# Will this change to a Trainium2 kernel pass its check?

The kernel runs 3 model parts in a row (gptneo, yuan, nllbd) on the 8 cores of one Trainium2 chip. It is written with Tile and Bass and kept as a source tree under src/, which a build step joins into one file. The check builds it, runs it in the instruction-level simulator with the race detector on, and compares the outputs with a reference. The source before the change passes.

## The change

~~~diff
--- a/src/common/layout.py
+++ b/src/common/layout.py
@@ -19,15 +19,16 @@
     "qk_cos": (114 * K, 2 * K, "qkv", "rope"),
     "qk_sin": (116 * K, 2 * K, "qkv", "rope"),
     "qk_rot": (118 * K, 2 * K, "qkv", "rope"),
-    **{f"k_raw{i}": (152 * K + 8 * K * i, 8 * K, "load", "keys1") for i in range(3)},
-    **{f"k_raw{i}": (56 * K - 8 * K * (i - 3), 8 * K, "keys0", "keys2") for i in range(3, 8)},
+    **{f"k_raw{i}": (152 * K + 8 * K * i, 8 * K, "load", "keys0") for i in range(3)},
+    **{f"k_raw{i}": (56 * K - 8 * K * (i - 3), 8 * K, "keys0", "keys1") for i in (3, 4)},
+    **{f"k_raw{i}": (152 * K + 8 * K * (i - 5), 8 * K, "sum0", "keys2") for i in (5, 6, 7)},
     **{f"k_t{i}": (64 * K + 8 * K * i, 8 * K, "keys0" if i < 5 else "keys2", "keys2") for i in range(8)},
     "s_t": (112 * K, 1 * K, "probs", "probs"),
     "p": (113 * K, 1 * K, "probs", "probs"),
-    "spread": (160 * K, 4 * K, "keys2", "probs"),
-    "p_blk": (164 * K, 4 * K, "probs", "values"),
-    "zeros": (159 * K, 1 * K, "keys2", "final"),
-    **{f"v_raw{i}": (8 * K * i, 8 * K, "qkv" if i < 3 else "probs", "values") for i in range(8)},
+    "spread": (148 * K, 4 * K, "rope", "probs"),
+    "p_blk": (118 * K, 4 * K, "probs", "values"),
+    "zeros": (205 * K + 512, 1 * K, "load", "final"),
+    **{f"v_raw{i}": (8 * K * i, 8 * K, "qkv", "values") for i in range(8)},
     "w_o": (128 * K, 8 * K, "keys2", "sum1"),
     "mix_t": (125 * K + 512, 512, "values", "part"),
     "yo_part0": (32 * K, 2 * K, "part", "sum1"),
@@ -41,7 +42,7 @@
     "mem_t": (118 * K, 6 * K, "memory", "ln2"),
     "kc_t": (124 * K, 768, "cross", "cross"),
     "vc": (124 * K + 768, 768, "cross", "crossmix"),
-    "rows3": (152 * K, 6 * K, "keys2", "final"),
+    "rows3": (152 * K, 6 * K, "probs", "final"),
     "xn3": (0, 2 * K, "self", "mlp"),
     "h3": (2 * K, 2 * K, "self", "mlp"),
     "q3_t": (4 * K, 256, "self", "cross"),
@@ -57,13 +58,13 @@
     "res_b": (16 * K, 2 * K, "mlp", "mlp"),
     "x_blk": (203 * K, 512, "load", "sum0"),
     "y0_blk": (203 * K + 512, 512, "sum0", "qkv"),
-    "y0_own": (203 * K, 512, "qkv", "selfmix"),
+    "y0_own": (203 * K, 512, "qkv", "crossmix"),
     "y1_blk0": (204 * K, 256, "sum1", "sum1"),
-    "y1_blk1": (204 * K + 256, 256, "sum1", "self"),
-    "v_new": (205 * K + 512, 1 * K, "qkv", "probs"),
+    "y1_blk1": (204 * K + 256, 256, "sum1", "crossmix"),
+    "v_new": (206 * K + 512, 1 * K, "qkv", "probs"),
     "q_bf": (123 * K, 512, "qkv", "rope"),
     "q_t": (204 * K + 512, 512, "qkv", "keys2"),
-    "pv_new": (124 * K, 512, "probs", "values"),
+    "pv_new": (122 * K, 512, "probs", "values"),
     "dot_junk": (123 * K + 512, 512, "qkv", "rope"),
     "stat": (205 * K, 256, "load", "final"),
     "rx_gptneo_parts": (176 * K, 4 * K, "load", "final"),
@@ -92,8 +93,8 @@
     "vec_rows1": (122 * K + 512, 256, "load", "load"),
     "gains_b": (122 * K + 768, 96, "load", "load"),
     "trig_b": (123 * K, 256, "load", "load"),
-    "vec_rows3": (158 * K, 256, "keys2", "probs"),
-    "gains3_b": (158 * K + 256, 96, "keys2", "probs"),
+    "vec_rows3": (158 * K, 256, "probs", "probs"),
+    "gains3_b": (158 * K + 256, 96, "probs", "probs"),
 }
 BANKS = {
     "vec_t1": (2, 1, "load", "load"),
@@ -136,28 +137,28 @@
     "s3_1": (0, 1, "selfmix", "selfmix"),
     "p3_t": (1, 1, "selfmix", "selfmix"),
     "mix3": (2, 1, "selfmix", "selfmix"),
-    "y1b": (3, 1, "selfmix", "selfmix"),
+    "y1b": (4, 1, "crossmix", "crossmix"),
     "c_t0": (0, 1, "cross", "cross"),
     "c_t1": (1, 1, "cross", "cross"),
     "cq": (3, 1, "cross", "cross"),
     "cs_0": (0, 1, "crossmix", "crossmix"),
-    "cs_1": (4, 1, "cross", "crossmix"),
+    "cs_1": (1, 1, "crossmix", "crossmix"),
     "cp_t": (5, 1, "crossmix", "crossmix"),
     "cmix": (3, 1, "crossmix", "crossmix"),
-    "m_t0": (1, 1, "mlp", "mlp"),
+    "m_t0": (0, 1, "mlp", "mlp"),
     "m_t1": (2, 1, "mlp", "mlp"),
     "hid3_0": (3, 1, "mlp", "mlp"),
     "hid3_1": (4, 1, "mlp", "mlp"),
     "part3_0": (5, 1, "mlp", "mlp"),
-    "part3_1": (0, 1, "mlp", "mlp"),
+    "part3_1": (1, 1, "mlp", "mlp"),
     "blk3": (1, 1, "final", "final"),
+    "warm_qkv": (1, 1, "keys1", "keys1"),
     "warm_v": (1, 1, "values", "values"),
     "warm_part": (1, 1, "part", "part"),
     "warm_ln1": (5, 1, "ln1", "ln1"),
     "warm_soft": (4, 1, "selfmix", "selfmix"),
     "warm_mix": (5, 1, "selfmix", "selfmix"),
     "warm_csoft": (2, 1, "crossmix", "crossmix"),
-    "warm_cmix": (1, 1, "crossmix", "crossmix"),
     "warm_ln3": (3, 1, "ln3", "ln3"),
     "warm_last": (2, 1, "final", "final"),
 }
--- a/src/nllbd/weights.py
+++ b/src/nllbd/weights.py
@@ -22,13 +22,12 @@
     _attention(env, "w_q", "w_k", "w_v")
 def second(env, arrived):
     env.stream.hold(arrived)
-    env.w_o3 = _full(env, "w_o", "w_o3")
     env.mem = env.sbuf("mem", [P, RT, D])
     env.stream.load(env.mem, env.ins["nllbd_mem"][:, :].rearrange("(r p) d -> p r d", p=P))
-    _attention(env, "w_cq")
+    env.w_o3 = _full(env, "w_o", "w_o3")
+    _attention(env, "w_ck", "w_cv", "w_cq")
 def third(env, arrived):
     env.stream.hold(arrived)
-    _attention(env, "w_ck", "w_cv")
     env.w_co3 = _full(env, "w_co", "w_co3")
     env.w_up3 = env.sbuf("w_up3", [P, KT, HID])
     env.stream.load(env.w_up3, _rows(env, "w_up"))
--- a/src/schedule.py
+++ b/src/schedule.py
@@ -15,39 +15,37 @@
         qkv.loads(env)
         consts.own_columns(env, k)
         consts.build(env, k)
+        prepare(env, k)
         h = prologue.norm(env, k)
         k.vecs1.finish(k)
         consts.trig(env, k)
         hid = up.run(env, k, h)
         part = down.run(env, hid)
-        for c in range(3, 8):
+        for c in (3, 4):
             cache.load(c)
         parts = combine.send(env, xch, part)
         for c in range(3):
             cache.turn(c)
+        for c in (5, 6, 7):
+            cache.load(c)
         y0 = combine.total(env, k, xch, parts)
-        cache.turn(3)
+        for c in (3, 4, 5):
+            cache.turn(c)
+        for c in range(6):
+            vals.load(c)
+        warm(env, k, "warm_qkv", 8)
         q = qkv.run(env, k, y0)
-        for c in range(3):
-            vals.load(c)
         outproj.own_columns(env, y0)
         probs.prepare(env, k)
-        prepare(env, k)
-        cache.turn(4)
+        outproj.loads(env)
+        for c in (6, 7):
+            vals.load(c)
+            cache.turn(c)
+        env.stream.store(env.outs[0][:, :], y0[:].rearrange("p r f -> p (r f)"))
+        s_t = scores.begin(env)
+        for c in range(8):
+            scores.chunk(env, q, cache, s_t, c)
         nllbd_weights.small(env, k)
-        s_t = scores.begin(env)
-        for c in range(4):
-            scores.chunk(env, q, cache, s_t, c)
-        for c in range(5, 8):
-            cache.turn(c)
-            scores.chunk(env, q, cache, s_t, c - 1)
-        scores.chunk(env, q, cache, s_t, 7)
-        for c in range(3, 6):
-            vals.load(c)
-        outproj.loads(env)
-        for c in range(6, 8):
-            vals.load(c)
-        env.stream.store(env.outs[0][:, :], y0[:].rearrange("p r f -> p (r f)"))
         p = probs.run(env, k, q, s_t)
         k.gains3.finish()
         k.vecs3.finish(k)
@@ -55,25 +53,25 @@
         mix = vals.run(p)
         sent0 = outproj.partial(env, xch, mix, 0)
         part1 = outproj.partial_sums(env, mix, 1)
-        warm(env, k, "warm_part", 8)
+        warm(env, k, "warm_part", 12)
         y1 = outproj.total(env, k, xch, sent0, 0)
         sent1 = outproj.send(xch, part1, 1)
         nllbd_weights.second(env, y1)
-        warm(env, k, "warm_ln1", 26)
+        warm(env, k, "warm_ln1", 22)
         res, heads = selfattn.run(env, k, xch, y1)
         mem = memory.turn(env, k)
+        warm(env, k, "warm_mix", 6)
         nllbd_weights.third(env, heads)
-        y1b = outproj.total(env, k, xch, sent1, 1)
-        warm(env, k, "warm_mix", 4)
         selfattn.finish(env, k, res, heads)
         memory.keys_values(env, k, mem)
         heads = cross.run(env, k, xch, res, mem)
+        y1b = outproj.total(env, k, xch, sent1, 1)
         for i, y in enumerate((y1, y1b)):
             env.stream.store(env.outs[1][:, i * 1024 : (i + 1) * 1024], y[:].rearrange("p r f -> p (r f)"))
-        warm(env, k, "warm_cmix", 10)
+        warm(env, k, "warm_csoft", 12)
         cross.finish(env, k, res, heads)
         warm(env, k, "warm_ln3", 9)
         part = mlp.run(env, k, res)
-        warm(env, k, "warm_last", 10)
+        warm(env, k, "warm_last", 13)
         final.run(env, k, xch, part)
 
--- a/src/yuan/values.py
+++ b/src/yuan/values.py
@@ -25,7 +25,7 @@
                         mix[:, i, :, :].rearrange("p a h -> p (a h)"), self.raw[c][:, i % CHUNK, u, :],
                         p.blk[:, u, i, :], start=False, stop=u == U - 1, skip_group_check=True,
                     )
-            if c > 2:
+            if 2 < c < CHUNKS - 1:
                 warm(self.env, self.k, "warm_v", 5)
         mix_t = self.env.sbuf("mix_t", [P, HEADS, P])
         nc.vector.tensor_copy(out=mix_t[:], in_=by_head)
~~~

## Review

The change moves SBUF offsets and lifetimes, PSUM banks, and the order of loads, turns and warm calls. Which tiles lie at which bytes, and for which phases, in the layout table before the change?

~~~text
$ cat -n src/common/layout.py | sed -n '1,80p'
1	K = 1024
2	STAGES = (
3	    "load", "norm", "up", "down", "keys0", "sum0", "keys1", "qkv", "rope", "keys2", "probs", "values", "part", "sum1",
4	    "ln1", "self", "selfmix", "memory", "ln2", "cross", "crossmix", "ln3", "mlp", "final",
5	)
6	BUFFERS = {
7	    **{f"g_up{i}": (8 * K * i, 8 * K, "load", "up") for i in range(4)},
8	    **{f"g_down{i}": (32 * K + 8 * K * i, 8 * K, "load", "down") for i in range(4)},
9	    "x0": (104 * K, 2 * K, "load", "norm"),
10	    "x1": (106 * K, 2 * K, "load", "norm"),
11	    "xn": (108 * K, 4 * K, "norm", "norm"),
12	    "h": (112 * K, 4 * K, "norm", "up"),
13	    "hid": (116 * K, 2 * K, "up", "down"),
14	    "part": (118 * K, 4 * K, "down", "sum0"),
15	    **{f"w_{n}": (128 * K + 8 * K * i, 8 * K, "load", "qkv") for i, n in enumerate("qkv")},
16	    "y0_t": (104 * K, 4 * K, "qkv", "qkv"),
17	    "sq_junk": (108 * K, 4 * K, "qkv", "qkv"),
18	    "qk_s": (112 * K, 2 * K, "qkv", "rope"),
19	    "qk_cos": (114 * K, 2 * K, "qkv", "rope"),
20	    "qk_sin": (116 * K, 2 * K, "qkv", "rope"),
21	    "qk_rot": (118 * K, 2 * K, "qkv", "rope"),
22	    **{f"k_raw{i}": (152 * K + 8 * K * i, 8 * K, "load", "keys1") for i in range(3)},
23	    **{f"k_raw{i}": (56 * K - 8 * K * (i - 3), 8 * K, "keys0", "keys2") for i in range(3, 8)},
24	    **{f"k_t{i}": (64 * K + 8 * K * i, 8 * K, "keys0" if i < 5 else "keys2", "keys2") for i in range(8)},
25	    "s_t": (112 * K, 1 * K, "probs", "probs"),
26	    "p": (113 * K, 1 * K, "probs", "probs"),
27	    "spread": (160 * K, 4 * K, "keys2", "probs"),
28	    "p_blk": (164 * K, 4 * K, "probs", "values"),
29	    "zeros": (159 * K, 1 * K, "keys2", "final"),
30	    **{f"v_raw{i}": (8 * K * i, 8 * K, "qkv" if i < 3 else "probs", "values") for i in range(8)},
31	    "w_o": (128 * K, 8 * K, "keys2", "sum1"),
32	    "mix_t": (125 * K + 512, 512, "values", "part"),
33	    "yo_part0": (32 * K, 2 * K, "part", "sum1"),
34	    "yo_part1": (34 * K, 2 * K, "part", "sum1"),
35	    "w_o3": (64 * K, 16 * K, "part", "selfmix"),
36	    "w_co3": (80 * K, 16 * K, "part", "crossmix"),
37	    "w_up3": (96 * K, 8 * K, "part", "mlp"),
38	    "w_down3": (104 * K, 8 * K, "part", "mlp"),
39	    **{f"w_att3_{i}": (136 * K + 2 * K * i, 2 * K, "values", "cross") for i in range(6)},
40	    "mem": (112 * K, 6 * K, "sum1", "memory"),
41	    "mem_t": (118 * K, 6 * K, "memory", "ln2"),
42	    "kc_t": (124 * K, 768, "cross", "cross"),
43	    "vc": (124 * K + 768, 768, "cross", "crossmix"),
44	    "rows3": (152 * K, 6 * K, "keys2", "final"),
45	    "xn3": (0, 2 * K, "self", "mlp"),
46	    "h3": (2 * K, 2 * K, "self", "mlp"),
47	    "q3_t": (4 * K, 256, "self", "cross"),
48	    "k3_t": (4 * K + 256, 256, "self", "self"),
49	    "v3": (4 * K + 512, 256, "self", "selfmix"),
50	    "mix3": (4 * K + 768, 256, "selfmix", "crossmix"),
51	    "p3": (5 * K, 3 * K, "self", "crossmix"),
52	    "pn3": (8 * K, 1536, "self", "crossmix"),
53	    "pt3": (10 * K, 1536, "selfmix", "crossmix"),
54	    "hid3": (12 * K, 1 * K, "mlp", "mlp"),
55	    "part3": (13 * K, 2 * K, "mlp", "final"),
56	    "blk3": (15 * K, 256, "final", "final"),
57	    "res_b": (16 * K, 2 * K, "mlp", "mlp"),
58	    "x_blk": (203 * K, 512, "load", "sum0"),
59	    "y0_blk": (203 * K + 512, 512, "sum0", "qkv"),
60	    "y0_own": (203 * K, 512, "qkv", "selfmix"),
61	    "y1_blk0": (204 * K, 256, "sum1", "sum1"),
62	    "y1_blk1": (204 * K + 256, 256, "sum1", "self"),
63	    "v_new": (205 * K + 512, 1 * K, "qkv", "probs"),
64	    "q_bf": (123 * K, 512, "qkv", "rope"),
65	    "q_t": (204 * K + 512, 512, "qkv", "keys2"),
66	    "pv_new": (124 * K, 512, "probs", "values"),
67	    "dot_junk": (123 * K + 512, 512, "qkv", "rope"),
68	    "stat": (205 * K, 256, "load", "final"),
69	    "rx_gptneo_parts": (176 * K, 4 * K, "load", "final"),
70	    "rx_gptneo_y": (180 * K, 4 * K, "load", "final"),
71	    "rx_yuan_parts0": (184 * K, 2 * K, "load", "final"),
72	    "rx_yuan_y0": (186 * K, 2 * K, "load", "final"),
73	    "rx_yuan_parts1": (188 * K, 2 * K, "load", "final"),
74	    "rx_yuan_y1": (190 * K, 2 * K, "load", "final"),
75	    "rx_nllbd_self": (192 * K, 2 * K, "load", "final"),
76	    "rx_nllbd_cross": (194 * K, 2 * K, "load", "final"),
77	    "rx_nllbd_parts": (196 * K, 2 * K, "load", "final"),
78	    "rx_nllbd_y": (198 * K, 2 * K, "load", "final"),
79	    "ident": (200 * K, 256, "load", "final"),
80	    "ident_f": (200 * K + 256, 512, "load", "final"),
~~~

The table lists offsets and stages: k_t5, k_t6 and k_t7 start at 104, 112 and 120 KiB from keys2, and y0_t starts at 104 KiB in qkv. Its users are not yet known. Where does src/ refer to BUFFERS, BANKS and STAGES?

~~~text
$ grep -rnE 'BUFFERS|BANKS|STAGES|layout|def warm|import_module' src
src/common/warm.py:6:def warm(env, k, bank, n):
src/common/arena.py:1:from src.common.layout import BANKS, BUFFERS, STAGES
src/common/arena.py:5:    order = {s: i for i, s in enumerate(STAGES)}
src/common/arena.py:6:    rows = [("sbuf", n, *r) for n, r in BUFFERS.items()] + [("psum", n, *r) for n, r in BANKS.items()]
src/common/arena.py:19:        at, size = BUFFERS[name][:2]
src/common/arena.py:26:        bank = BANKS[name][0]
src/common/layout.py:2:STAGES = (
src/common/layout.py:6:BUFFERS = {
src/common/layout.py:98:BANKS = {
src/common/exchange.py:2:BUFFERS = {
src/common/exchange.py:20:        self.rx = {n: self.env.sbuf("rx_" + n, s, BF16) for n, s in BUFFERS.items()}
~~~

The grep pointed to src/common/arena.py as the user of the tables. How does it check the stages, and does a tile take its bytes from raw addresses or from pools?

~~~text
$ cat -n src/common/arena.py | sed -n '1,60p'
1	from src.common.layout import BANKS, BUFFERS, STAGES
2	BANK = 2048
3	SIZE = {"float32": 4, "bfloat16": 2}
4	def check():
5	    order = {s: i for i, s in enumerate(STAGES)}
6	    rows = [("sbuf", n, *r) for n, r in BUFFERS.items()] + [("psum", n, *r) for n, r in BANKS.items()]
7	    for i, (kind, name, at, size, first, last) in enumerate(rows):
8	        assert order[first] <= order[last], name
9	        for kind2, name2, at2, size2, first2, last2 in rows[:i]:
10	            bytes_meet = kind == kind2 and at < at2 + size2 and at2 < at + size
11	            lives_meet = order[first] <= order[last2] and order[first2] <= order[last]
12	            assert not (bytes_meet and lives_meet), f"{name} and {name2} share {kind} bytes while both live"
13	class Arena:
14	    def __init__(self, tc, stack):
15	        check()
16	        self._sbuf = stack.enter_context(tc.sbuf_pool(name="arena", bufs=1))
17	        self._psum = stack.enter_context(tc.psum_pool(name="banks", bufs=1))
18	    def sbuf(self, name, shape, dtype):
19	        at, size = BUFFERS[name][:2]
20	        need = SIZE[dtype.name] if hasattr(dtype, "name") else 4
21	        for n in shape[1:]:
22	            need *= n
23	        assert need <= size, f"{name} needs {need} bytes, the plan has {size}"
24	        return self._sbuf.tile(list(shape), dtype, name=name, tag=name, offset=at)
25	    def psum(self, name, shape, dtype):
26	        bank = BANKS[name][0]
27	        return self._psum.tile(list(shape), dtype, name=name, tag=name, offset=bank * BANK)
~~~

The change reorders the calls in the schedule. What is the whole order of calls before the change?

~~~text
$ cat -n src/schedule.py | sed -n '1,80p'
1	from src.common import consts, exchange
2	from src.common.warm import prepare, warm
3	from src.gptneo import combine, down, prologue, up
4	from src.nllbd import cross, final, memory, mlp, selfattn
5	from src.nllbd import weights as nllbd_weights
6	from src.yuan import keys, outproj, probs, qkv, scores, values
7	def run(env):
8	    with env.tc.manual_schedule(), exchange.Exchange(env) as xch:
9	        k = consts.loads(env)
10	        cache = keys.Keys(env, k)
11	        vals = values.Values(env, k)
12	        prologue.loads(env)
13	        for c in range(3):
14	            cache.load(c)
15	        qkv.loads(env)
16	        consts.own_columns(env, k)
17	        consts.build(env, k)
18	        h = prologue.norm(env, k)
19	        k.vecs1.finish(k)
20	        consts.trig(env, k)
21	        hid = up.run(env, k, h)
22	        part = down.run(env, hid)
23	        for c in range(3, 8):
24	            cache.load(c)
25	        parts = combine.send(env, xch, part)
26	        for c in range(3):
27	            cache.turn(c)
28	        y0 = combine.total(env, k, xch, parts)
29	        cache.turn(3)
30	        q = qkv.run(env, k, y0)
31	        for c in range(3):
32	            vals.load(c)
33	        outproj.own_columns(env, y0)
34	        probs.prepare(env, k)
35	        prepare(env, k)
36	        cache.turn(4)
37	        nllbd_weights.small(env, k)
38	        s_t = scores.begin(env)
39	        for c in range(4):
40	            scores.chunk(env, q, cache, s_t, c)
41	        for c in range(5, 8):
42	            cache.turn(c)
43	            scores.chunk(env, q, cache, s_t, c - 1)
44	        scores.chunk(env, q, cache, s_t, 7)
45	        for c in range(3, 6):
46	            vals.load(c)
47	        outproj.loads(env)
48	        for c in range(6, 8):
49	            vals.load(c)
50	        env.stream.store(env.outs[0][:, :], y0[:].rearrange("p r f -> p (r f)"))
51	        p = probs.run(env, k, q, s_t)
52	        k.gains3.finish()
53	        k.vecs3.finish(k)
54	        nllbd_weights.first(env)
55	        mix = vals.run(p)
56	        sent0 = outproj.partial(env, xch, mix, 0)
57	        part1 = outproj.partial_sums(env, mix, 1)
58	        warm(env, k, "warm_part", 8)
59	        y1 = outproj.total(env, k, xch, sent0, 0)
60	        sent1 = outproj.send(xch, part1, 1)
61	        nllbd_weights.second(env, y1)
62	        warm(env, k, "warm_ln1", 26)
63	        res, heads = selfattn.run(env, k, xch, y1)
64	        mem = memory.turn(env, k)
65	        nllbd_weights.third(env, heads)
66	        y1b = outproj.total(env, k, xch, sent1, 1)
67	        warm(env, k, "warm_mix", 4)
68	        selfattn.finish(env, k, res, heads)
69	        memory.keys_values(env, k, mem)
70	        heads = cross.run(env, k, xch, res, mem)
71	        for i, y in enumerate((y1, y1b)):
72	            env.stream.store(env.outs[1][:, i * 1024 : (i + 1) * 1024], y[:].rearrange("p r f -> p (r f)"))
73	        warm(env, k, "warm_cmix", 10)
74	        cross.finish(env, k, res, heads)
75	        warm(env, k, "warm_ln3", 9)
76	        part = mlp.run(env, k, res)
77	        warm(env, k, "warm_last", 10)
78	        final.run(env, k, xch, part)
~~~

The arena takes fixed offsets from one SBUF and one PSUM pool, and its assertion compares stages declared by hand; run opens a manual_schedule. Fixed offsets can put two tiles on the same bytes. The docs may describe how placed tiles are released. Which pages speak of manual_schedule or tile offset?

~~~text
$ grep -rnE 'manual_schedule|offset|overlap' docs
(library or docs, not printed)
~~~

The docs grep pointed to docs/trainium-docs/programming-models/02-tile.md, line 29 and a section on tile offsets. What does that section say about waits between tiles on the same bytes?

~~~text
$ grep -rnE 'Tile offsets|offset=|same bytes|earlier tile|manual_schedule|deadlock|release' docs/trainium-docs/programming-models/02-tile.md
(library or docs, not printed)
~~~

The docs section said that Tile makes the first write of a placed tile wait for the last use of tiles written earlier on its bytes. The change puts cache.turn(5) ahead of qkv.run; which tiles do load and turn allocate and write?

~~~text
$ cat -n src/yuan/keys.py | sed -n '1,50p'
1	from src.common.env import BF16, P
2	from src.common.turn import copy
3	from src.yuan.config import CHUNK, CHUNKS, E, G, SUB, U
4	ENGINES = (0, 1, 0, 0, 1, 0, 1, 0)
5	def groups_of(cache):
6	    return cache[:, :, :, :].rearrange("b k s e -> (b k s e)").rearrange("(i p x) -> p i x", p=P, x=U * E)
7	class Keys:
8	    def __init__(self, env, k):
9	        self.env, self.k = env, k
10	        self.src = groups_of(env.ins["yuan_k_past"])
11	        self.raw, self.k_t = {}, []
12	    def load(self, c):
13	        raw = self.raw[c] = self.env.sbuf(f"k_raw{c}", [P, CHUNK, U, E])
14	        self.env.stream.load(raw, self.src[:, c * CHUNK : (c + 1) * CHUNK, :], raw[:].rearrange("p i u e -> p i (u e)"))
15	    def turn(self, c):
16	        nc, raw = self.env.nc, self.raw[c]
17	        self.k_t.append(self.env.sbuf(f"k_t{c}", [P, CHUNK, G, P]))
18	        for i in range(CHUNK):
19	            turn = c * CHUNK + i
20	            bank = self.env.psum(f"k_t{turn % 4}", [P, G, U, SUB], BF16)
21	            for u in range(U):
22	                nc.tensor.transpose(bank[:, :, u, :], raw[:, i, u, :], self.k.ident[:])
23	            copy(self.env, ENGINES[turn % 8], self.k_t[c][:, i, :, :], bank[:].rearrange("p g u s -> p g (u s)"))
~~~

y0_t at 104 KiB and sq_junk at 108 KiB belong to stage qkv in the table. Which lines of qkv allocate and use them?

~~~text
$ cat -n src/yuan/qkv.py | sed -n '1,70p'
1	from src.common.env import ACT, ALU, BF16, F32, P
2	from src.common.norm import rms_scale
3	from src.common.stream import LONGEST
4	from src.common.turn import turn_columns
5	from src.yuan.config import D, EPS, HEADS, KT, SCALE
6	class Query:
7	    pass
8	def loads(env):
9	    env.w_qkv = []
10	    for n in "qkv":
11	        w = env.sbuf("w_" + n, [P, KT, 256])
12	        env.stream.load(w, env.ins["yuan_w_" + n][:, :].rearrange("(p j) n -> p j n", p=P), longest=LONGEST)
13	        env.w_qkv.append(w)
14	def run(env, k, y0):
15	    nc = env.nc
16	    flat = y0[:].rearrange("p r f -> p (r f)")
17	    junk = env.sbuf("sq_junk", [P, D])
18	    rstd, rstd_q = rms_scale(env, k.stat, junk[:], flat, D, EPS, SCALE)
19	    h = env.sbuf("y0_t", [P, KT, P])
20	    turn_columns(env, k, h, flat, ("h_t0", "h_t1"), k.gains["yuan_g_a"])
21	    qk, v = env.psum("qk", [P, 512]), env.psum("v", [P, 256])
22	    for j in range(KT):
23	        for acc, w in zip((qk[:, 0:256], qk[:, 256:512], v[:]), env.w_qkv):
24	            first = j == 0 and w is not env.w_qkv[1]
25	            nc.tensor.matmul(acc, h[:, j, :], w[:, j, :], start=first, stop=j == KT - 1, skip_group_check=True)
26	    out = Query()
27	    s = env.sbuf("qk_s", [P, 4, 2, 64], F32)
28	    s_flat = s[:].rearrange("p h c e -> p (h c e)")
29	    nc.scalar.activation(out=s_flat[:, 0:256], in_=qk[:, 0:256], func=ACT.Copy, scale=rstd_q)
30	    nc.scalar.activation(out=s_flat[:, 256:512], in_=qk[:, 256:512], func=ACT.Copy, scale=rstd)
31	    out.v = env.sbuf("v_new", [P, HEADS, P], F32)
32	    nc.vector.tensor_scalar(
33	        out=out.v[:].rearrange("p h e -> p (h e)"), in0=v[:], scalar1=rstd, scalar2=None, op0=ALU.mult
34	    )
35	    rot = _turn(env, k, s)
36	    q = env.sbuf("q_bf", [P, HEADS, P])
37	    nc.vector.tensor_copy(out=q[:], in_=rot[:, 0:2, :])
38	    turned = env.psum("q_t", [P, HEADS, P], BF16)
39	    for head in range(HEADS):
40	        nc.tensor.transpose(turned[:, head, :], q[:, head, :], k.ident[:])
41	    out.q_t = env.sbuf("q_t", [P, HEADS, P])
42	    nc.vector.tensor_copy(out=out.q_t[:], in_=turned[:])
43	    out.s_new = k.stat[:, 32:34]
44	    dots = env.sbuf("dot_junk", [P, P], F32)
45	    for head in range(HEADS):
46	        nc.vector.tensor_tensor_reduce(
47	            out=dots[:], in0=rot[:, head, :], in1=rot[:, 2 + head, :], scale=1.0, scalar=0.0, op0=ALU.mult, op1=ALU.add,
48	            accum_out=k.stat[:, 32 + head : 33 + head],
49	        )
50	    return out
51	def _turn(env, k, s):
52	    nc = env.nc
53	    cos, sin = env.sbuf("qk_cos", [P, 4, 2, 64], F32), env.sbuf("qk_sin", [P, 4, 2, 64], F32)
54	    for i, t in enumerate((cos, sin)):
55	        trig = k.trig[:, i, :].unsqueeze(1).to_broadcast([P, 8, 64])
56	        nc.vector.tensor_tensor(
57	            out=t[:].rearrange("p h c e -> p (h c) e"), in0=s[:].rearrange("p h c e -> p (h c) e"), in1=trig, op=ALU.mult
58	        )
59	    rot = env.sbuf("qk_rot", [P, 4, P], F32)
60	    nc.vector.tensor_tensor(out=rot[:, :, 0:64], in0=cos[:, :, 0, :], in1=sin[:, :, 1, :], op=ALU.subtract)
61	    nc.vector.tensor_tensor(out=rot[:, :, 64:128], in0=cos[:, :, 1, :], in1=sin[:, :, 0, :], op=ALU.add)
62	    return rot
~~~

scores.chunk is called for all eight chunks after qkv.run in the changed schedule. Which tiles does scores.chunk read, and when does it read the k_t tile of a chunk?

~~~text
$ cat -n src/yuan/scores.py | sed -n '1,40p'
1	from src.common.env import P
2	from src.yuan.config import CHUNK, G, HEADS, SEQS
3	def begin(env):
4	    return env.psum("s_t", [P, HEADS, P])
5	def chunk(env, q, keys, s_t, c):
6	    for i in range(CHUNK):
7	        for g in range(G):
8	            b, head = SEQS * (c * CHUNK + i) + g // HEADS, g % HEADS
9	            env.nc.tensor.matmul(
10	                s_t[:, head, b : b + 1], keys.k_t[c][:, i, g, :], q.q_t[:, head, b : b + 1], start=True, stop=True
11	            )
~~~

In keys.py line 17 turn allocates k_t5 (104 KiB), in qkv.py lines 17 to 20 sq_junk and y0_t follow, and scores.py line 10 reads k_t[c] later. qkv.py line 18 passes sq_junk at 108 KiB to rms_scale, imported from src/common/norm.py. Which engine writes the junk output there?

~~~text
$ cat -n src/common/norm.py | sed -n '1,50p'
1	from src.common.env import ACT, ALU, AXIS, F32
2	def inverse_root(env, stat, x):
3	    env.nc.gpsimd.tensor_tensor(out=x, in0=x, in1=stat[:, 63:64], op=ALU.pow)
4	def layer_stats(env, stat, chunks, eps):
5	    nc, n = env.nc, len(chunks)
6	    parts = stat[:, 0 : 6 * n].rearrange("p (n s) -> p n s", s=6)
7	    for i, chunk in enumerate(chunks):
8	        nc.vector.bn_stats(out=parts[:, i, :], in_=chunk)
9	    mv = stat[:, 24:26]
10	    nc.vector.bn_aggr(out=mv, in_=parts)
11	    mean, rstd, shift = stat[:, 24:25], stat[:, 26:27], stat[:, 27:28]
12	    nc.vector.tensor_scalar(out=rstd, in0=stat[:, 25:26], scalar1=eps, scalar2=None, op0=ALU.add)
13	    inverse_root(env, stat, rstd)
14	    nc.vector.tensor_scalar(out=shift, in0=mean, scalar1=rstd, scalar2=-1.0, op0=ALU.mult, op1=ALU.mult)
15	    return mean, rstd, shift
16	def normalize(env, out, chunks, mean, rstd, shift):
17	    nc, at = env.nc, 0
18	    for i, chunk in enumerate(chunks):
19	        n = chunk.shape[1]
20	        if i % 2 == 0:
21	            nc.vector.tensor_scalar(
22	                out=out[:, at : at + n], in0=chunk, scalar1=mean, scalar2=rstd, op0=ALU.subtract, op1=ALU.mult
23	            )
24	        else:
25	            nc.scalar.activation(out=out[:, at : at + n], in_=chunk, func=ACT.Identity, bias=shift, scale=rstd)
26	        at += n
27	def rms_scale(env, stat, junk, x, width, eps, factor):
28	    nc = env.nc
29	    total, rstd, scaled = stat[:, 28:29], stat[:, 29:30], stat[:, 30:31]
30	    nc.scalar.activation(out=junk, in_=x, func=ACT.Square, accum_out=total)
31	    nc.vector.tensor_scalar(out=rstd, in0=total, scalar1=1.0 / width, scalar2=eps, op0=ALU.mult, op1=ALU.add)
32	    inverse_root(env, stat, rstd)
33	    nc.vector.tensor_scalar(out=scaled, in0=rstd, scalar1=factor, scalar2=None, op0=ALU.mult)
34	    return rstd, scaled
~~~

v_new would end at 206.5 + 1 = 207.5 KiB and zeros at 206.5 KiB per partition, and the top address is still open. What do the Tile and chip pages say of the SBUF capacity per partition on Trainium2 and of the bytes a kernel may use?

~~~text
$ grep -rnE '(192|207|208|20[0-9](\.[0-9]+)?) ?(KiB|KB)|212[,0-9]{3,4}|21[0-9]{4} bytes' docs/trainium-docs
(library or docs, not printed)
~~~

01-sbuf.md line 288 puts the usable size near 207.87 KiB, above v_new's end at 207.5 KiB. The change also moves the second outproj.total behind cross.run; both take xch, the Exchange of schedule.py line 8. Which semaphores and waits does src/common/exchange.py give its buffers?

~~~text
$ cat -n src/common/exchange.py | sed -n '1,60p'
1	from src.common.env import BF16, CORES, P
2	BUFFERS = {
3	    "gptneo_parts": [P, CORES, 2 * P],
4	    "gptneo_y": [P, CORES, 2 * P],
5	    "yuan_parts0": [P, CORES, P],
6	    "yuan_y0": [P, CORES, P],
7	    "yuan_parts1": [P, CORES, P],
8	    "yuan_y1": [P, CORES, P],
9	    "nllbd_self": [P, CORES, P],
10	    "nllbd_cross": [P, CORES, P],
11	    "nllbd_parts": [P, CORES, P],
12	    "nllbd_y": [P, CORES, P],
13	}
14	GATHER = "R p f -> S p R f"
15	SCATTER = "R p (S f) -> S p R f"
16	class Exchange:
17	    def __init__(self, env):
18	        self.env = env
19	    def __enter__(self):
20	        self.rx = {n: self.env.sbuf("rx_" + n, s, BF16) for n, s in BUFFERS.items()}
21	        self.cm = self.env.tc.collective(
22	            replica_groups=[list(range(CORES))], shared_outs=[t[:] for t in self.rx.values()], sems=len(self.rx)
23	        )
24	        self.cc = self.cm.__enter__()
25	        self.sem = dict(zip(self.rx, self.cc.sems))
26	        return self
27	    def __exit__(self, *exc):
28	        return self.cm.__exit__(*exc)
29	    def _send(self, name, src, **how):
30	        dst = self.rx[name]
31	        inc = self.cc.remote_dma_broadcast_einops(dst[:], src, remote_sem=self.sem[name], **how)
32	        self.cc.wait_inc(self.sem[name], inc, acquire=[dst[:]])
33	        return dst
34	    def gather(self, name, src):
35	        return self._send(name, src, repeat=GATHER)
36	    def scatter(self, name, src):
37	        return self._send(name, src, rearrange=SCATTER)
~~~

02-tile.md says that the first write of a placed tile waits for the last use of earlier tiles on its bytes; exchange.py gives each buffer its own semaphore and calls cc.wait_inc on it in _send, with the buffer in acquire=. With k_t5 at 104 to 112 KiB written ahead of qkv.run, does the check report a cycle of waits?

## Verdict

1. The change calls cache.turn(5) before qkv.run; before, turn(5) stood after it. The layout still states keys2 for k_t5, so Arena.check passes: it compares declared stages, not the order of calls.
2. k_t5 starts at 64 + 8 x 5 = 104 KiB and has 8 KiB in the table, up to 112 KiB. In the same table, sq_junk starts at 108 KiB and y0_t at 104 KiB.
3. Tile makes the first writes of sq_junk (ScalarE activation, norm.py line 30) and y0_t wait for the last use of k_t5. That use is the tensor matmul of scores.chunk(5), after qkv.run.
4. That matmul also needs q_t, computed from y0_t, and manual_schedule keeps it behind the qkv matmuls that read y0_t. The waits form a cycle. Before, y0_t and sq_junk were finished before turn(5), so no cycle existed.
5. The highest end, v_new at 206.5 + 1 = 207.5 KiB, lies below about 207.87 KiB usable. The second outproj.total moves behind cross.run, but each exchange buffer has its own semaphore (exchange.py line 25), so neither count meets the other's.
6. Still open: the new load order, and the moved cs_1 and y1b banks, and the warm call that now names warm_csoft. They weigh less than the cycle, which likely stops the build first.

Forecast: deadlock.

## The check

~~~text
tile_stack_gptneo_yuan_nllbd.py: 33 modules, 1136 lines
E   concourse.bass_interp.DeadlockException: Deadlock detected!
E   Tile w_o_937 (needed by I-2395, InstRemoteWaitInc from src/common/stream.py:12) is waiting for a slot of tag 'w_o' (without tag= or offset=, a tile's tag is its name) of pool 'arena' (bufs=1); live tiles on the bytes of that tag's free slots: w_q_205.
E   Tile sq_junk_816 (needed by I-817, InstActivation from src/common/norm.py:30) is waiting for a slot of tag 'sq_junk' (without tag= or offset=, a tile's tag is its name) of pool 'arena' (bufs=1); live tiles on the bytes of that tag's free slots: k_t5_736.
E   If tiles on the same bytes must be live at the same time, give one of them other bytes, for example with offset= or a larger ring window.
Core 0 deadlocked waiting for tile slot w_o_937 (space=SB, bytes=1048576, tag=Some("w_o_arena_95")) in I-2395
Core 0 deadlocked waiting for tile slot sq_junk_816 (space=SB, bytes=524288, tag=Some("sq_junk_arena_95")) in I-817
(cores stuck: [0]; every core's waits and its program are in check.log)
1 failed
~~~

## Finding the cause

The check answers the question with yes: sq_junk_816 waits on the bytes of k_t5_736, and w_o_937 waits for w_q_205. Which other instructions does check.log show waiting?

~~~text
$ grep -rnE 'waiting for|k_t5|sq_junk|y0_t' check.log
2:Core 0, ins I-818, InstTensorScalarPtr from src/common/norm.py:31 deadlocked waiting for instruction I-817, InstActivation from src/common/norm.py:30 to complete in instruction I-818
3:Core 0, ins I-819, InstTensorTensor from src/common/norm.py:3 deadlocked waiting for instruction I-818, InstTensorScalarPtr from src/common/norm.py:31 to complete in instruction I-819
4:Core 0, ins I-820, InstTensorScalarPtr from src/common/norm.py:33 deadlocked waiting for instruction I-819, InstTensorTensor from src/common/norm.py:3 to complete in instruction I-820
5:Core 0, ins I-820, InstTensorScalarPtr from src/common/norm.py:33 deadlocked waiting for instruction I-818, InstTensorScalarPtr from src/common/norm.py:31 to start in instruction I-820
6:Core 0, ins I-831, InstTensorScalarPtr from src/common/turn.py:23 deadlocked waiting for instruction I-820, InstTensorScalarPtr from src/common/norm.py:33 to start in instruction I-831
7:Core 0, ins I-832, InstTensorScalarPtr from src/common/turn.py:23 deadlocked waiting for instruction I-831, InstTensorScalarPtr from src/common/turn.py:23 to start in instruction I-832
8:Core 0, ins I-833, InstTensorScalarPtr from src/common/turn.py:23 deadlocked waiting for instruction I-831, InstTensorScalarPtr from src/common/turn.py:23 to start in instruction I-833
9:Core 0, ins I-833, InstTensorScalarPtr from src/common/turn.py:23 deadlocked waiting for instruction I-832, InstTensorScalarPtr from src/common/turn.py:23 to start in instruction I-833
10:Core 0, ins I-834, InstTensorScalarPtr from src/common/turn.py:23 deadlocked waiting for instruction I-832, InstTensorScalarPtr from src/common/turn.py:23 to start in instruction I-834
11:Core 0, ins I-834, InstTensorScalarPtr from src/common/turn.py:23 deadlocked waiting for instruction I-831, InstTensorScalarPtr from src/common/turn.py:23 to start in instruction I-834
12:Core 0, ins I-834, InstTensorScalarPtr from src/common/turn.py:23 deadlocked waiting for instruction I-833, InstTensorScalarPtr from src/common/turn.py:23 to start in instruction I-834
13:Core 0, ins I-835, InstTensorScalarPtr from src/common/turn.py:23 deadlocked waiting for instruction I-834, InstTensorScalarPtr from src/common/turn.py:23 to start in instruction I-835
14:Core 0, ins I-835, InstTensorScalarPtr from src/common/turn.py:23 deadlocked waiting for instruction I-831, InstTensorScalarPtr from src/common/turn.py:23 to start in instruction I-835
15:Core 0, ins I-835, InstTensorScalarPtr from src/common/turn.py:23 deadlocked waiting for instruction I-833, InstTensorScalarPtr from src/common/turn.py:23 to start in instruction I-835
16:Core 0, ins I-835, InstTensorScalarPtr from src/common/turn.py:23 deadlocked waiting for instruction I-832, InstTensorScalarPtr from src/common/turn.py:23 to start in instruction I-835
17:Core 0, ins I-836, InstTensorScalarPtr from src/common/turn.py:23 deadlocked waiting for instruction I-834, InstTensorScalarPtr from src/common/turn.py:23 to start in instruction I-836
[cut]
~~~

The table's changed entries decide where sq_junk and y0_t could go. Which bytes between 0 and 128 KiB does the changed table leave free during qkv?

~~~text
$ cat -n src/common/layout.py | sed -n '6,44p'
6	BUFFERS = {
7	    **{f"g_up{i}": (8 * K * i, 8 * K, "load", "up") for i in range(4)},
8	    **{f"g_down{i}": (32 * K + 8 * K * i, 8 * K, "load", "down") for i in range(4)},
9	    "x0": (104 * K, 2 * K, "load", "norm"),
10	    "x1": (106 * K, 2 * K, "load", "norm"),
11	    "xn": (108 * K, 4 * K, "norm", "norm"),
12	    "h": (112 * K, 4 * K, "norm", "up"),
13	    "hid": (116 * K, 2 * K, "up", "down"),
14	    "part": (118 * K, 4 * K, "down", "sum0"),
15	    **{f"w_{n}": (128 * K + 8 * K * i, 8 * K, "load", "qkv") for i, n in enumerate("qkv")},
16	    "y0_t": (104 * K, 4 * K, "qkv", "qkv"),
17	    "sq_junk": (108 * K, 4 * K, "qkv", "qkv"),
18	    "qk_s": (112 * K, 2 * K, "qkv", "rope"),
19	    "qk_cos": (114 * K, 2 * K, "qkv", "rope"),
20	    "qk_sin": (116 * K, 2 * K, "qkv", "rope"),
21	    "qk_rot": (118 * K, 2 * K, "qkv", "rope"),
22	    **{f"k_raw{i}": (152 * K + 8 * K * i, 8 * K, "load", "keys0") for i in range(3)},
23	    **{f"k_raw{i}": (56 * K - 8 * K * (i - 3), 8 * K, "keys0", "keys1") for i in (3, 4)},
24	    **{f"k_raw{i}": (152 * K + 8 * K * (i - 5), 8 * K, "sum0", "keys2") for i in (5, 6, 7)},
25	    **{f"k_t{i}": (64 * K + 8 * K * i, 8 * K, "keys0" if i < 5 else "keys2", "keys2") for i in range(8)},
26	    "s_t": (112 * K, 1 * K, "probs", "probs"),
27	    "p": (113 * K, 1 * K, "probs", "probs"),
28	    "spread": (148 * K, 4 * K, "rope", "probs"),
29	    "p_blk": (118 * K, 4 * K, "probs", "values"),
30	    "zeros": (205 * K + 512, 1 * K, "load", "final"),
31	    **{f"v_raw{i}": (8 * K * i, 8 * K, "qkv", "values") for i in range(8)},
32	    "w_o": (128 * K, 8 * K, "keys2", "sum1"),
33	    "mix_t": (125 * K + 512, 512, "values", "part"),
34	    "yo_part0": (32 * K, 2 * K, "part", "sum1"),
35	    "yo_part1": (34 * K, 2 * K, "part", "sum1"),
36	    "w_o3": (64 * K, 16 * K, "part", "selfmix"),
37	    "w_co3": (80 * K, 16 * K, "part", "crossmix"),
38	    "w_up3": (96 * K, 8 * K, "part", "mlp"),
39	    "w_down3": (104 * K, 8 * K, "part", "mlp"),
40	    **{f"w_att3_{i}": (136 * K + 2 * K * i, 2 * K, "values", "cross") for i in range(6)},
41	    "mem": (112 * K, 6 * K, "sum1", "memory"),
42	    "mem_t": (118 * K, 6 * K, "memory", "ln2"),
43	    "kc_t": (124 * K, 768, "cross", "cross"),
44	    "vc": (124 * K + 768, 768, "cross", "crossmix"),
~~~

The order of loads and turns around qkv.run decides which bytes are given back in time. Which load or turn stands where in the changed schedule, above all those of k_raw3, k_raw4 and v_raw7?

~~~text
$ cat -n src/schedule.py | sed -n '19,52p'
19	        h = prologue.norm(env, k)
20	        k.vecs1.finish(k)
21	        consts.trig(env, k)
22	        hid = up.run(env, k, h)
23	        part = down.run(env, hid)
24	        for c in (3, 4):
25	            cache.load(c)
26	        parts = combine.send(env, xch, part)
27	        for c in range(3):
28	            cache.turn(c)
29	        for c in (5, 6, 7):
30	            cache.load(c)
31	        y0 = combine.total(env, k, xch, parts)
32	        for c in (3, 4, 5):
33	            cache.turn(c)
34	        for c in range(6):
35	            vals.load(c)
36	        warm(env, k, "warm_qkv", 8)
37	        q = qkv.run(env, k, y0)
38	        outproj.own_columns(env, y0)
39	        probs.prepare(env, k)
40	        outproj.loads(env)
41	        for c in (6, 7):
42	            vals.load(c)
43	            cache.turn(c)
44	        env.stream.store(env.outs[0][:, :], y0[:].rearrange("p r f -> p (r f)"))
45	        s_t = scores.begin(env)
46	        for c in range(8):
47	            scores.chunk(env, q, cache, s_t, c)
48	        nllbd_weights.small(env, k)
49	        p = probs.run(env, k, q, s_t)
50	        k.gains3.finish()
51	        k.vecs3.finish(k)
52	        nllbd_weights.first(env)
~~~

The message names slots of placed tiles, so a moved tile must not meet another live one. Which lines of src/ use the value tiles v_raw after the loads?

~~~text
$ grep -rnE 'v_raw|self\.raw|y0_t|sq_junk' src
src/common/consts.py:17:        self.env, self.raw = env, env.sbuf(name + "_b", [P, self.width])
src/common/consts.py:19:            self.raw, [(self.raw[:, a:b], env.ins[one][:].rearrange("(p j) -> p j", p=P)) for one, (a, b) in self.at.items()],
src/common/consts.py:23:        self.env.nc.vector.tensor_copy(out=self.tile[:], in_=self.raw[:])
src/common/layout.py:16:    "y0_t": (104 * K, 4 * K, "qkv", "qkv"),
src/common/layout.py:17:    "sq_junk": (108 * K, 4 * K, "qkv", "qkv"),
src/common/layout.py:31:    **{f"v_raw{i}": (8 * K * i, 8 * K, "qkv", "values") for i in range(8)},
src/yuan/values.py:9:        self.raw = []
src/yuan/values.py:11:        raw = self.env.sbuf(f"v_raw{c}", [P, CHUNK, U, E])
src/yuan/values.py:12:        self.raw.append(raw)
src/yuan/values.py:25:                        mix[:, i, :, :].rearrange("p a h -> p (a h)"), self.raw[c][:, i % CHUNK, u, :],
src/yuan/qkv.py:17:    junk = env.sbuf("sq_junk", [P, D])
src/yuan/qkv.py:19:    h = env.sbuf("y0_t", [P, KT, P])
src/yuan/keys.py:11:        self.raw, self.k_t = {}, []
src/yuan/keys.py:13:        raw = self.raw[c] = self.env.sbuf(f"k_raw{c}", [P, CHUNK, U, E])
src/yuan/keys.py:16:        nc, raw = self.env.nc, self.raw[c]
~~~

check.log lines 2 to 17 show instructions that depend on I-817, the sq_junk write. Line 31 of the changed table declares v_raw7 on k_raw3's bytes, 56 to 64 KiB, from qkv on, but by the order of calls no tile uses them between turn(3) and v_raw7's load. Does moving y0_t and sq_junk there cure the cycle?

The message names sq_junk_816, written at norm.py:30, waiting on the live k_t5_736. The changed schedule.py lines 32 to 33 turn chunk 5 before qkv.run on line 37. k_t5 starts at 64 + 8 x 5 = 104 KiB and occupies 8 KiB, which is where layout.py lines 16 and 17 put y0_t and sq_junk. The last reader of k_t5 is scores.chunk(5), lines 46 to 47; it needs the q_t that qkv.run computes, so the release waits for qkv and qkv waits for the release. w_o_937 waits as a consequence: w_q lies on its bytes and is last read by the blocked qkv matmuls. The change moved turn(5) and left layout.py line 25 stating keys2 for k_t5, so Arena.check saw no clash.

~~~diff
--- a/src/common/layout.py
+++ b/src/common/layout.py
@@ -13,8 +13,8 @@
     "hid": (116 * K, 2 * K, "up", "down"),
     "part": (118 * K, 4 * K, "down", "sum0"),
     **{f"w_{n}": (128 * K + 8 * K * i, 8 * K, "load", "qkv") for i, n in enumerate("qkv")},
-    "y0_t": (104 * K, 4 * K, "qkv", "qkv"),
-    "sq_junk": (108 * K, 4 * K, "qkv", "qkv"),
+    "y0_t": (56 * K, 4 * K, "qkv", "qkv"),
+    "sq_junk": (60 * K, 4 * K, "qkv", "qkv"),
     "qk_s": (112 * K, 2 * K, "qkv", "rope"),
     "qk_cos": (114 * K, 2 * K, "qkv", "rope"),
     "qk_sin": (116 * K, 2 * K, "qkv", "rope"),
@@ -22,13 +22,13 @@
     **{f"k_raw{i}": (152 * K + 8 * K * i, 8 * K, "load", "keys0") for i in range(3)},
     **{f"k_raw{i}": (56 * K - 8 * K * (i - 3), 8 * K, "keys0", "keys1") for i in (3, 4)},
     **{f"k_raw{i}": (152 * K + 8 * K * (i - 5), 8 * K, "sum0", "keys2") for i in (5, 6, 7)},
-    **{f"k_t{i}": (64 * K + 8 * K * i, 8 * K, "keys0" if i < 5 else "keys2", "keys2") for i in range(8)},
+    **{f"k_t{i}": (64 * K + 8 * K * i, 8 * K, "keys0" if i < 6 else "keys2", "keys2") for i in range(8)},
     "s_t": (112 * K, 1 * K, "probs", "probs"),
     "p": (113 * K, 1 * K, "probs", "probs"),
     "spread": (148 * K, 4 * K, "rope", "probs"),
     "p_blk": (118 * K, 4 * K, "probs", "values"),
     "zeros": (205 * K + 512, 1 * K, "load", "final"),
-    **{f"v_raw{i}": (8 * K * i, 8 * K, "qkv", "values") for i in range(8)},
+    **{f"v_raw{i}": (8 * K * i, 8 * K, "qkv" if i < 7 else "rope", "values") for i in range(8)},
     "w_o": (128 * K, 8 * K, "keys2", "sum1"),
     "mix_t": (125 * K + 512, 512, "values", "part"),
     "yo_part0": (32 * K, 2 * K, "part", "sum1"),
~~~

The build likely finds an order and the check likely passes: k_raw3 is turned before qkv.run, v_raw7 is loaded after it, and k_t5 keeps its bytes until its scores. What remains uncertain is the later PSUM bank moves and the stream order, whose helpers were not all read.

~~~text
tile_stack_gptneo_yuan_nllbd.py: 33 modules, 1136 lines
Relative error of output 0 in the simulator: 2.730e-03
Relative error of output 1 in the simulator: 4.047e-03
Relative error of output 2 in the simulator: 6.748e-03
1 passed
~~~

The fix was run again with one part left out at a time (lines of the changed kernel):
- src/common/layout.py:16: needed; without it: E   AssertionError: k_t5 and y0_t share sbuf bytes while both live
- src/common/layout.py:25: not needed, the check passes without it.
- src/common/layout.py:31: needed; without it: E   AssertionError: v_raw7 and y0_t share sbuf bytes while both live

What is left of the fix, which passes:

~~~diff
--- a/src/common/layout.py
+++ b/src/common/layout.py
@@ -13,8 +13,8 @@
     "hid": (116 * K, 2 * K, "up", "down"),
     "part": (118 * K, 4 * K, "down", "sum0"),
     **{f"w_{n}": (128 * K + 8 * K * i, 8 * K, "load", "qkv") for i, n in enumerate("qkv")},
-    "y0_t": (104 * K, 4 * K, "qkv", "qkv"),
-    "sq_junk": (108 * K, 4 * K, "qkv", "qkv"),
+    "y0_t": (56 * K, 4 * K, "qkv", "qkv"),
+    "sq_junk": (60 * K, 4 * K, "qkv", "qkv"),
     "qk_s": (112 * K, 2 * K, "qkv", "rope"),
     "qk_cos": (114 * K, 2 * K, "qkv", "rope"),
     "qk_sin": (116 * K, 2 * K, "qkv", "rope"),
@@ -28,7 +28,7 @@
     "spread": (148 * K, 4 * K, "rope", "probs"),
     "p_blk": (118 * K, 4 * K, "probs", "values"),
     "zeros": (205 * K + 512, 1 * K, "load", "final"),
-    **{f"v_raw{i}": (8 * K * i, 8 * K, "qkv", "values") for i in range(8)},
+    **{f"v_raw{i}": (8 * K * i, 8 * K, "qkv" if i < 7 else "rope", "values") for i in range(8)},
     "w_o": (128 * K, 8 * K, "keys2", "sum1"),
     "mix_t": (125 * K + 512, 512, "values", "part"),
     "yo_part0": (32 * K, 2 * K, "part", "sum1"),
~~~

## Why

The changed schedule.py turns key chunk 5 before qkv.run. That writes k_t5, 8 KiB from 104 KiB, the bytes where layout.py placed y0_t and sq_junk. The sq_junk write at norm.py:30 then waits for k_t5, whose reader scores.chunk(5) needs q_t from that same qkv.run: Tile's scheduler reported "Deadlock detected!" at the build, naming sq_junk and k_t5. Arena.check compares declared stages, and k_t5 still said keys2, so it raised nothing. Moving y0_t and sq_junk to 56 and 60 KiB, with v_raw7 declared from rope, passed; both tiles moved together, so the runs do not separate their waits.

In these runs, k_t5 written before qkv.run and read after it failed while y0_t and sq_junk lay on its bytes, and the kernel passed when turn(5) followed qkv.run or those two tiles lay elsewhere.

Read before the verdict: src/common/layout.py:1-80, src/common/arena.py:1-60, src/schedule.py:1-80, src/yuan/keys.py:1-50, src/yuan/qkv.py:1-70, src/yuan/scores.py:1-40, src/common/norm.py:1-50, src/common/exchange.py:1-60.
